# Will this change to a Trainium2 kernel pass its check?

The kernel runs 3 model parts in a row (siglip, confl, internlm) on the 8 cores of one Trainium2 chip. It is written with Tile and Bass and kept as a source tree under src/, which a build step joins into one file. The check builds it, runs it in the instruction-level simulator with the race detector on, and compares the outputs with a reference. The source before the change passes.

## The change

~~~diff
--- a/src/common/exchange.py
+++ b/src/common/exchange.py
@@ -1,6 +1,6 @@
 class Exchange:
     def __init__(self, cc):
-        self.cc, self.used = cc, 0
+        self.cc, self.used, self.credits = cc, 0, {}
     def _sem(self):
         self.used += 1
         return self.cc.sems[self.used - 1]
@@ -14,4 +14,16 @@
             recv.rearrange("p r f -> p (r f)"), send.rearrange("p s f -> p (s f)"), remote_sem=sem, rearrange="R p (S f) -> S p (R f)", sizes={"S": 8}
         )
         self.cc.wait_inc(sem, inc, acquire=[recv])
+    def grant(self, name, *buffers):
+        sem = self._sem()
+        signal = self.cc.remote_sem_update_broadcast(sem, release=[b[:] for b in buffers])
+        self.credits[name] = (sem, signal.ins.remote_sem_inc())
+    def claim(self, name):
+        if name in self.credits:
+            self.cc.wait_inc(*self.credits.pop(name), block_collective=True)
+    def centred(self, halls, rall, h, rs, hold=False):
+        self.claim("hall")
+        for every, mine in zip(halls, h):
+            self.gather(every[:], mine[:].rearrange("p k t -> p (k t)"))
+        self.gather(rall[:], rs, hold)
 
--- a/src/common/ffn.py
+++ b/src/common/ffn.py
@@ -26,6 +26,7 @@
                     nc.vector.tensor_tensor(ps, ps, rs[0:n], OP.mult).then_inc(dv, 1)
                     nc.scalar.wait_ge(dv, m + 1)
                     nc.scalar.activation(hid[m][0:n, :], A.f32(m, 512)[0:n], func, bias=bias[0:n, m : m + 1]).then_inc(ac, 1)
+    e.X.grant("hall", *halls, rs)
 def down(e, hid, width, w, send, recv):
     nc, A = e.nc, e.A
     pe, dv, ac = sems(e, "pe", "dv", "ac")
@@ -50,6 +51,7 @@
                     nc.vector.wait_ge(pe, j + 1)
                     nc.vector.tensor_copy(dst, src).then_inc(dv, 1)
                 m += 1
+        e.X.claim(f"recv{i}")
         e.X.scatter(recv[i][:], piece[:])
 def total(e, recv, scale, xb, outs, used):
     nc, c, A = e.nc, e.c, e.A
@@ -69,4 +71,6 @@
             for o in outs:
                 nc.vector.scalar_tensor_tensor(o[:, m : m + size, :], A.f32(bank[i], size, 64), scale, xb[:, m : m + size, :], op0=OP.mult, op1=OP.add).then_inc(dv, 1)
             m += size
+    for i, piece in enumerate(recv):
+        e.X.grant(f"recv{i}", piece)
 
--- a/src/confl/attn.py
+++ b/src/confl/attn.py
@@ -8,7 +8,7 @@
         self.pe, self.sem = sems(e, "fp", "fe")
     def __call__(self, i):
         nc, s, A = self.e.nc, self.e.cf, self.e.A
-        if i == 1:
+        if i == 3:
             ps = A.bf(5, 4, 2, DH)
             for t in range(4):
                 op = nc.tensor.transpose(ps[:, t, :, :].rearrange("p h e -> p (h e)"), s.vT[:, t * 128 : (t + 1) * 128], self.e.c.ident_b[:])
--- a/src/confl/ffn.py
+++ b/src/confl/ffn.py
@@ -13,11 +13,9 @@
 def normed(e, n, x, xm, src, hold=False):
     nc, s = e.nc, e.cf
     norm.center(e, x, xm, K, W, 1, [s.h0, s.h1], s.sq[:, :, 0:W], [1, 2], {"x": src, "sq": s.sq}, AF.Silu, 5)
-    for h, every in ((s.h0, s.hall0), (s.h1, s.hall1)):
-        e.X.gather(every[:], h[:].rearrange("p k t -> p (k t)"))
+    e.X.centred((s.hall0, s.hall1), s.rall, (s.h0, s.h1), e.c.rs[:, 0:W], hold)
     nc.gpsimd.tensor_scalar(s.xb[:], norm.spread(vec(s, f"b_{n}down"), W), 0.5, None, op0=OP.mult)
     nc.gpsimd.tensor_tensor(s.xb[:], s.xb[:], x, OP.add)
-    e.X.gather(s.rall[:], e.c.rs[:, 0:W], hold)
 def up_down(e, n, up, down):
     s, b = e.cf, COL2[f"b_{n}up"]
     hid = [s.hid0, s.hid1, s.hid2, s.hid3]
--- a/src/confl/qkv.py
+++ b/src/confl/qkv.py
@@ -19,9 +19,7 @@
 def normed(e):
     s = e.cf
     norm.center(e, s.xf, s.xm, K, W, 1, [s.h0, s.h1], s.sq[:, :, 0:W], [1, 2], {"x": [s.xf, s.xm], "sq": s.sq}, AF.Exp, 5)
-    for h, every in ((s.h0, s.hall0), (s.h1, s.hall1)):
-        e.X.gather(every[:], h[:].rearrange("p k t -> p (k t)"))
-    e.X.gather(s.rall[:], e.c.rs[:, 0:W])
+    e.X.centred((s.hall0, s.hall1), s.rall, (s.h0, s.h1), e.c.rs[:, 0:W])
     e.nc.gpsimd.memset(s.q0[64:128, :], 0.0)
     e.nc.gpsimd.memset(s.q1[0:64, :], 0.0)
 def qkv(e):
@@ -30,7 +28,7 @@
     order = ((1, "b_k", 1.0, s.qraw[:, 1, :]), (0, "b_q", SCALE, s.qraw[:, 0, :]), (2, "b_vln", 1.0, s.vT[:]))
     done = {
         (pe, 5): aps(s.wqkv, s.hall0, s.hall1, e.c.rotT, s.qraw) + banks(e, 3, 4, 5, 6, 7), (pe, 6): aps(e.c.ones_b) + banks(e, 2), (ac, 3): aps(s.qraw, s.vT, s.cols2) + banks(e, 3, 4, 5),
-        (dv, 6): aps(s.k), (dv, 9): aps(s.q0), (dv, 10): aps(s.rall, s.qraw, s.t1, s.t2, s.cos, s.sin, s.q1) + banks(e, 3, 4, 5, 6, 7),
+        (dv, 5): aps(s.k), (dv, 8): aps(s.q0), (dv, 9): aps(s.q1), (dv, 10): aps(s.rall, s.qraw, s.t1, s.t2, s.cos, s.sin) + banks(e, 3, 4, 5, 6, 7),
     }
     with e.tc.tile_critical(done=done):
         for half, hall in enumerate((s.hall0, s.hall1)):
@@ -40,11 +38,14 @@
                     op = nc.tensor.matmul(A.f32(3 + n, 8, 64), lhsT=lhsT, rhs=hall[:, :, k * 64 : (k + 1) * 64], start=half + k == 0, stop=half * k == 3)
                 if half:
                     op.then_inc(pe, 1)
-        for n, (i, b, scale, out) in enumerate(order):
+        def scaled(n, count):
+            i, b, scale, out = order[n]
             nc.vector.wait_ge(pe, n + 1)
             nc.vector.tensor_tensor(A.f32(3 + n, 8, 64), A.f32(3 + n, 8, 64), s.rall[:], OP.mult).then_inc(dv, 1)
-            nc.scalar.wait_ge(dv, n + 1)
+            nc.scalar.wait_ge(dv, count)
             nc.scalar.activation(out, A.f32(3 + n, 512), AF.Identity, bias=s.cols2[:, COL2[b] : COL2[b] + 1], scale=scale).then_inc(ac, 1)
+        scaled(0, 1)
+        scaled(1, 2)
         for n in range(2):
             i = 1 - n
             nc.tensor.wait_ge(ac, n + 1)
@@ -53,8 +54,10 @@
             nc.vector.tensor_tensor(s.t1[:, i, :], s.qraw[:, i, :], s.cos[:], OP.mult).then_inc(dv, 1)
             nc.vector.wait_ge(pe, 4 + n)
             nc.vector.tensor_tensor(s.t2[:, i, :], A.f32(6 + n, 512), s.sin[:], OP.mult).then_inc(dv, 1)
-            nc.vector.wait_ge(dv, 3 * n + 5)
+            nc.vector.wait_ge(dv, 3 * n + 4)
             for rows, out in ((slice(0, 64), s.q0), (slice(64, 128), s.q1)) if n else ((slice(0, 128), s.k),):
                 nc.vector.tensor_tensor(out[rows, :], s.t1[rows, i, :], s.t2[rows, i, :], OP.add).then_inc(dv, 1)
+        scaled(2, 10)
         busy(e, 2, 7).then_inc(pe, 1)
+    e.X.grant("hall", s.hall0, s.hall1, s.rall)
 
--- a/src/main.py
+++ b/src/main.py
@@ -31,7 +31,7 @@
     e.stream = Stream(e)
     with tc.manual_schedule():
         consts.build(e)
-        with tc.collective(replica_groups=[list(range(8))], shared_outs=[t[:] for t in arrivals], sems=30) as cc:
+        with tc.collective(replica_groups=[list(range(8))], shared_outs=[t[:] for t in arrivals], sems=42) as cc:
             e.X = Exchange(cc)
             run(e)
 
--- a/src/schedule.py
+++ b/src/schedule.py
@@ -80,6 +80,8 @@
     cf_ffn.second(e)
     cache.turn_keys(e, range(5, 8))
     cf_ffn.total(e)
+    e.stream.after(e.cf.recv2)
+    sg_ffn.store(e)
     cf_out.output(e)
     cf_out.turned(e)
     cache.turn_keys(e, range(8, 16))
@@ -92,8 +94,6 @@
     il_attn.scores(e)
     il_attn.mix(e)
     keep_warm(e, 7, 15)
-    e.stream.after(e.il.mall)
-    sg_ffn.store(e)
     il_out.output(e)
 def run(e):
     siglip(e)
--- a/src/siglip/norm_in.py
+++ b/src/siglip/norm_in.py
@@ -43,6 +43,6 @@
                 ps = A.bf(k // 2, 2, 4, 128)[:, k % 2, t, :]
                 op = nc.tensor.transpose(ps, xn[:, t, :, k], e.c.ident_b[:])
             if t < 3:
-                busy(e, 6, 4)
+                busy(e, 6, 2)
         op.then_inc(pe, 1)
 
--- a/src/siglip/proj.py
+++ b/src/siglip/proj.py
@@ -10,8 +10,6 @@
     used = {"src": [s.mixr, s.mixT], "x": [s.xb], "cols": [s.cols], "out": [s.x1], "copy": [s.xm]}
     proj.project(e, K, W, s.wo, s.xb, s.x1, s.xm, [0, 1, 2, 3, 4], used, recv=recv, bias=s.cols[:, 54:63], src=s.mixT)
     norm.center(e, s.x1, s.xm, K, W, 0, [s.h0, s.h1], s.sq, [6, 7], {"x": [s.x1, s.xm], "sq": s.sq}, AF.Gelu_apprx_tanh, 5)
-    for h, every in ((s.h0, s.hall0), (s.h1, s.hall1)):
-        e.X.gather(every[:], h[:].rearrange("p k t -> p (k t)"))
-    e.X.gather(s.rall[:], e.c.rs[:, 0:W])
+    e.X.centred((s.hall0, s.hall1), s.rall, (s.h0, s.h1), e.c.rs[:, 0:W])
     nc.gpsimd.tensor_tensor(s.xb[:], s.x1[:], norm.spread(s.cols[:, 45:54], W), OP.add)
 
~~~

## Review

The diff adds grant and claim credits to Exchange, draws more semaphores (30 becomes 42), and moves sg_ffn.store earlier. Starting from the Exchange calls in the diff, this grep over src asks which places gather, scatter, total or store, and in which file each one stands, so that the semaphores can be counted and each credit can be paired.

~~~text
$ grep -rnE 'X\.(gather|scatter|[a-z_]+)\(|ffn\.(up|down|total|store|second|normed)|def (total|down|up|store|normed|second|up_down)|stream\.after|_sem\(' src
src/schedule.py:22:    e.stream.after(e.sg.mixr)
src/schedule.py:29:    e.stream.after(e.sg.hall1)
src/schedule.py:34:    sg_ffn.up(e)
src/schedule.py:36:    sg_ffn.down(e)
src/schedule.py:39:    sg_ffn.total(e)
src/schedule.py:44:    e.stream.after(e.cf.hall1)
src/schedule.py:50:    cf_ffn.total(e)
src/schedule.py:54:    e.stream.after(e.cf.hall1)
src/schedule.py:63:    e.stream.after(e.cf.mixr)
src/schedule.py:78:    e.stream.after(e.cf.hall1)
src/schedule.py:80:    cf_ffn.second(e)
src/schedule.py:82:    cf_ffn.total(e)
src/schedule.py:95:    e.stream.after(e.il.mall)
src/schedule.py:96:    sg_ffn.store(e)
src/internlm/attn.py:69:    e.X.gather(s.mall[:], s.mixT[:])
src/internlm/out.py:12:    e.X.gather(s.yall[:], s.y2[:])
src/common/proj.py:62:def store(e, out, every):
src/common/ffn.py:6:def up(e, halls, rs, K, w, width, bias, func, hid, used):
src/common/ffn.py:29:def down(e, hid, width, w, send, recv):
src/common/ffn.py:53:        e.X.scatter(recv[i][:], piece[:])
src/common/ffn.py:54:def total(e, recv, scale, xb, outs, used):
src/common/exchange.py:4:    def _sem(self):
src/common/exchange.py:8:        sem = self._sem()
src/common/exchange.py:12:        sem = self._sem()
src/confl/attn.py:33:    e.X.scatter(s.mixr[:], s.mixs[:])
src/confl/ffn.py:13:def normed(e, n, x, xm, src, hold=False):
src/confl/ffn.py:17:        e.X.gather(every[:], h[:].rearrange("p k t -> p (k t)"))
src/confl/ffn.py:20:    e.X.gather(s.rall[:], e.c.rs[:, 0:W], hold)
src/confl/ffn.py:21:def up_down(e, n, up, down):
src/confl/ffn.py:26:def total(e):
src/confl/ffn.py:37:def second(e):
src/confl/qkv.py:13:    e.X.gather(s.halo[:, 1:9, :, :].rearrange("p r k t -> p r (k t)"), s.hs[:].rearrange("p k t -> p (k t)"))
src/confl/qkv.py:19:def normed(e):
src/confl/qkv.py:23:        e.X.gather(every[:], h[:].rearrange("p k t -> p (k t)"))
src/confl/qkv.py:24:    e.X.gather(s.rall[:], e.c.rs[:, 0:W])
src/confl/out.py:11:    e.X.gather(s.zall[:], s.yT[:].rearrange("p k t -> p (k t)"), hold=True)
src/confl/out.py:16:    e.X.gather(e.cf.yall[:], e.cf.yn[:])
src/confl/out.py:17:def store(e):
src/siglip/proj.py:14:        e.X.gather(every[:], h[:].rearrange("p k t -> p (k t)"))
src/siglip/proj.py:15:    e.X.gather(s.rall[:], e.c.rs[:, 0:W])
(46 lines in all)
~~~

The list showed Exchange uses in siglip, confl and internlm, and stream.after and store positions in src/schedule.py. From those lines this read asks in which order the phases run, what stands between cf_ffn.total and the old place of sg_ffn.store, and where stream.after takes cf tiles.

~~~text
$ cat -n src/schedule.py | sed -n '14,93p'
14	    il_load.rows(e)
15	    consts.edges(e)
16	    cf_load.weights_ffn1(e)
17	    sg_qkv.qkv(e)
18	    sg_attn.attention(e)
19	    sg_proj.residual_in(e)
20	    sg_ffn.prepare(e)
21	    keep_warm(e, 6, 18)
22	    e.stream.after(e.sg.mixr)
23	    cache.load_keys(e, range(0, 8))
24	    sg_proj.project(e)
25	    cf_load.vectors(e)
26	    il_load.vectors(e)
27	    cf_load.rotary(e)
28	    cf_ffn.prepare(e, "f1", e.cf.f1up, 6)
29	    e.stream.after(e.sg.hall1)
30	    cf_load.weights_qkv(e)
31	    cache.load_values(e, range(0, 2))
32	    cf_load.diagonals(e, range(0, 1))
33	    keep_warm(e, 7, 6)
34	    sg_ffn.up(e)
35	    cf_load.diagonals(e, range(1, 2))
36	    sg_ffn.down(e)
37	    cf_qkv.prepare(e)
38	    keep_warm(e, 6, 5)
39	    sg_ffn.total(e)
40	def confl(e):
41	    cf_ffn.norm_first(e)
42	    cf_load.diagonals(e, range(2, 5))
43	    keep_warm(e, 7, 22)
44	    e.stream.after(e.cf.hall1)
45	    cf_load.weights_out(e)
46	    il_load.angles(e)
47	    cf_ffn.first(e)
48	    cf_load.diagonals(e, range(5, 8))
49	    keep_warm(e, 6, 8)
50	    cf_ffn.total(e)
51	    cf_qkv.normed(e)
52	    cf_qkv.halo(e)
53	    keep_warm(e, 7, 18)
54	    e.stream.after(e.cf.hall1)
55	    cf_load.weights_pw1(e, 0)
56	    cf_load.weights_pw1(e, 1)
57	    cf_load.weights_pw2(e)
58	    cf_qkv.qkv(e)
59	    cf_attn.attention(e)
60	    cf_proj.window(e)
61	    keep_warm(e, 7, 6)
62	    cf_proj.project(e)
63	    e.stream.after(e.cf.mixr)
64	    cf_load.weights_ffn2(e)
65	    cache.load_keys(e, range(8, 16))
66	    conv.gate(e)
67	    il_load.weights_qkv(e)
68	    cache.load_values(e, range(2, 3))
69	    cf_ffn.prepare(e, "f2", e.cf.f2up, 0)
70	    conv.taps(e)
71	    conv.finish(e)
72	    cf_ffn.norm_second(e)
73	    cache.turn_keys(e, range(0, 5))
74	    keep_warm(e, 5, 6)
75	    sg_ffn.turned(e)
76	    sg_ffn.gather(e)
77	    il_qkv.merge(e, range(0, 8))
78	    e.stream.after(e.cf.hall1)
79	    cache.load_values(e, range(3, 4))
80	    cf_ffn.second(e)
81	    cache.turn_keys(e, range(5, 8))
82	    cf_ffn.total(e)
83	    cf_out.output(e)
84	    cf_out.turned(e)
85	    cache.turn_keys(e, range(8, 16))
86	def internlm(e):
87	    il_qkv.qkv(e)
88	    cf_out.gather(e)
89	    il_qkv.residual(e)
90	    cf_out.store(e)
91	    il_load.weights_out(e)
92	    il_attn.scores(e)
93	    il_attn.mix(e)
~~~

The schedule puts cf_ffn.second and cf_ffn.total at lines 80 to 82, sg_ffn.gather at 76 and cf_out.output and cf_out.turned at 83 and 84. The new store goes between 82 and 83, waiting on e.cf.recv2. From confl/ffn.py, named in the first list, this read asks what up_down passes for recv, how many pieces there are, and what total reads.

~~~text
$ cat -n src/confl/ffn.py | sed -n '1,45p'
1	from concourse import mybir
2	from src.common import ffn as f
3	from src.common import fold, norm
4	from src.confl.config import COL, COL2, FF, K, W
5	OP, AF = mybir.AluOpType, mybir.ActivationFunctionType
6	def vec(s, name, n=8):
7	    return s.cols[:, COL[name] : COL[name] + n]
8	def prepare(e, n, up, bank):
9	    s, b = e.cf, COL2[f"b_{n}up"]
10	    bias = s.cols2[:, b : b + 4]
11	    c = COL["b_" + n]
12	    fold.fold(e, up, K, [(0, FF, bias, 1.0, bias)], vec(s, "g_" + n), s.b16[:, c : c + 8], bank, {"b16": s.b16, "cols": [s.cols, s.cols2]})
13	def normed(e, n, x, xm, src, hold=False):
14	    nc, s = e.nc, e.cf
15	    norm.center(e, x, xm, K, W, 1, [s.h0, s.h1], s.sq[:, :, 0:W], [1, 2], {"x": src, "sq": s.sq}, AF.Silu, 5)
16	    for h, every in ((s.h0, s.hall0), (s.h1, s.hall1)):
17	        e.X.gather(every[:], h[:].rearrange("p k t -> p (k t)"))
18	    nc.gpsimd.tensor_scalar(s.xb[:], norm.spread(vec(s, f"b_{n}down"), W), 0.5, None, op0=OP.mult)
19	    nc.gpsimd.tensor_tensor(s.xb[:], s.xb[:], x, OP.add)
20	    e.X.gather(s.rall[:], e.c.rs[:, 0:W], hold)
21	def up_down(e, n, up, down):
22	    s, b = e.cf, COL2[f"b_{n}up"]
23	    hid = [s.hid0, s.hid1, s.hid2, s.hid3]
24	    f.up(e, [s.hall0, s.hall1], s.rall, K, up, FF, s.cols2[:, b : b + 4], AF.Silu, hid, [s.cols2])
25	    f.down(e, hid, FF, down, [s.send0, s.send1, s.send2], [s.recv0, s.recv1, s.recv2])
26	def total(e):
27	    s = e.cf
28	    f.total(e, [s.recv0, s.recv1, s.recv2], 0.5, s.xb, [s.xm, s.xf], [s.xb])
29	def norm_first(e):
30	    y = e.sg.yT
31	    normed(e, "f1", y[:, 0:8, :], y[:, 0:8, :], [y])
32	def first(e):
33	    up_down(e, "f1", e.cf.f1up, e.cf.f1down)
34	def norm_second(e):
35	    s = e.cf
36	    normed(e, "f2", s.xf[:], s.xm, [s.xf, s.xm], hold=True)
37	def second(e):
38	    up_down(e, "f2", e.cf.f2up, e.cf.f2down)
~~~

From the diff's grant and claim hunks, this read of common/ffn.py asks which engines read the halls and rs in up, which semaphores order them, which engine last reads recv in total, and what the tile_critical blocks declare as done for these tiles.

~~~text
$ cat -n src/common/ffn.py | sed -n '1,74p'
1	from concourse import mybir
2	from src.common.order import aps, banks, sems, table
3	OP, AF = mybir.AluOpType, mybir.ActivationFunctionType
4	def tiles(n):
5	    return [(a, min(128, n - a)) for a in range(0, n, 128)]
6	def up(e, halls, rs, K, w, width, bias, func, hid, used):
7	    nc, A = e.nc, e.A
8	    pe, dv, ac = sems(e, "pe", "dv", "ac")
9	    ms, cut = tiles(width), K // 2
10	    done = {
11	        (pe, len(ms)): aps(w, *halls) + banks(e, *range(len(ms))), (dv, len(ms)): aps(rs) + banks(e, *range(len(ms))),
12	        (ac, len(ms)): aps(*used) + banks(e, *range(len(ms))),
13	    }
14	    for m, t in enumerate(hid):
15	        done[(ac, m + 1)] = [*done.get((ac, m + 1), []), t[:]]
16	    with e.tc.tile_critical(done=done):
17	        for i, (a, b) in enumerate(((0, cut), (cut, K))):
18	            for m, (f, n) in enumerate(ms):
19	                ps = A.f32(m, 8, 64)[0:n]
20	                for k in range(a, b):
21	                    rhs = halls[i][:, :, (k - a) * 64 : (k - a + 1) * 64]
22	                    op = nc.tensor.matmul(ps, lhsT=w[:, k, f : f + n], rhs=rhs, start=k == 0, stop=k == K - 1)
23	                if i:
24	                    op.then_inc(pe, 1)
25	                    nc.vector.wait_ge(pe, m + 1)
26	                    nc.vector.tensor_tensor(ps, ps, rs[0:n], OP.mult).then_inc(dv, 1)
27	                    nc.scalar.wait_ge(dv, m + 1)
28	                    nc.scalar.activation(hid[m][0:n, :], A.f32(m, 512)[0:n], func, bias=bias[0:n, m : m + 1]).then_inc(ac, 1)
29	def down(e, hid, width, w, send, recv):
30	    nc, A = e.nc, e.A
31	    pe, dv, ac = sems(e, "pe", "dv", "ac")
32	    ks, m = tiles(width), 0
33	    for i, piece in enumerate(send):
34	        n = piece.shape[2] // 64
35	        bank = [(0 if i % 2 else 5) + j for j in range(n)]
36	        done = {
37	            (pe, n): aps(w, *hid) + banks(e, *bank),
38	            (dv, (n + 1) // 2): aps(piece) + banks(e, *bank[0::2]), (ac, n // 2): aps(piece) + banks(e, *bank[1::2]),
39	        }
40	        with e.tc.tile_critical(done=done):
41	            for j in range(n):
42	                for k, (_, rows) in enumerate(ks):
43	                    op = nc.tensor.matmul(A.f32(bank[j], 512), lhsT=w[0:rows, k, m * 128 : (m + 1) * 128], rhs=hid[k][0:rows, :], start=k == 0, stop=k == len(ks) - 1)
44	                op.then_inc(pe, 1)
45	                dst, src = piece[:, :, j * 64 : (j + 1) * 64], A.f32(bank[j], 8, 64)
46	                if j % 2:
47	                    nc.scalar.wait_ge(pe, j + 1)
48	                    nc.scalar.copy(dst, src).then_inc(ac, 1)
49	                else:
50	                    nc.vector.wait_ge(pe, j + 1)
51	                    nc.vector.tensor_copy(dst, src).then_inc(dv, 1)
52	                m += 1
53	        e.X.scatter(recv[i][:], piece[:])
54	def total(e, recv, scale, xb, outs, used):
55	    nc, c, A = e.nc, e.c, e.A
56	    pe, dv, ac = sems(e, "pe", "dv", "ac")
57	    bank, n = [3, 4, 0][: len(recv)], len(recv)
58	    done = {(pe, n): aps(c.ident_b, *recv) + banks(e, *bank), (dv, len(outs) * n): aps(*outs[1:], *used) + banks(e, *bank), (ac, 1): aps(c.scrap)}
59	    done.setdefault((dv, len(outs) * (n - 1) + 1), []).extend(aps(outs[0]))
60	    with e.tc.tile_critical(done=done):
61	        table(e, AF.Sqrt).then_inc(ac, 1)
62	        m = 0
63	        for i, piece in enumerate(recv):
64	            size = piece.shape[2] // 64
65	            for r in range(8):
66	                op = nc.tensor.matmul(A.f32(bank[i], size * 64), lhsT=c.ident_b[:], rhs=piece[:, r, :], start=r == 0, stop=r == 7)
67	            op.then_inc(pe, 1)
68	            nc.vector.wait_ge(pe, i + 1)
69	            for o in outs:
70	                nc.vector.scalar_tensor_tensor(o[:, m : m + size, :], A.f32(bank[i], size, 64), scale, xb[:, m : m + size, :], op0=OP.mult, op1=OP.add).then_inc(dv, 1)
71	            m += size
~~~

In up the tensor engine reads the halls and vector reads rs; in total the tensor engine reads each recv, and the done tables carry these. What grant adds on top depends on gather, scatter and hold, so this read of the Exchange file in the diff asks how each of them takes its semaphore and waits.

~~~text
$ cat -n src/common/exchange.py | sed -n '1,18p'
1	class Exchange:
2	    def __init__(self, cc):
3	        self.cc, self.used = cc, 0
4	    def _sem(self):
5	        self.used += 1
6	        return self.cc.sems[self.used - 1]
7	    def gather(self, every, mine, hold=False):
8	        sem = self._sem()
9	        inc = self.cc.remote_dma_broadcast_einops(every, mine, remote_sem=sem, repeat="R p f -> S p R f")
10	        self.cc.wait_inc(sem, inc, acquire=[every], block_collective=hold)
11	    def scatter(self, recv, send):
12	        sem = self._sem()
13	        inc = self.cc.remote_dma_broadcast_einops(
14	            recv.rearrange("p r f -> p (r f)"), send.rearrange("p s f -> p (s f)"), remote_sem=sem, rearrange="R p (S f) -> S p (R f)", sizes={"S": 8}
15	        )
16	        self.cc.wait_inc(sem, inc, acquire=[recv])
~~~

Both up and total showed their readers, which leaves the meaning of the new calls open. From the names in the diff, this grep of the library asks where remote_sem_update_broadcast, block_collective, remote_sem_inc, wait_inc and the collective's checks are defined.

~~~text
$ grep -rnE 'remote_sem_update_broadcast|block_collective|remote_sem_inc|def wait_inc|shared_outs|def collective' lib/concourse
(library or docs, not printed)
~~~

Exchange takes a fresh semaphore per call and waits with acquire. The library grep pointed to lib/concourse/open_sends.py line 656, a message naming block_collective. Hazards so far: the final hall and recv credits are never claimed, the semaphore count may be short of 42, the V transpose moved, store moved, qkv counts. What does that check demand of sends and waits?

~~~text
$ cat -n lib/concourse/open_sends.py | sed -n '600,678p'
(library or docs, not printed)
~~~

Those lines hold a refusal about descriptor-ring resets and sends that count on their own local_sem, and did not speak of unclaimed credits. The earlier library grep also pointed to lib/concourse/tile.py line 607, which speaks of block_collective and a token. What do a collective's sends, wait_inc and releases order?

~~~text
$ cat -n lib/concourse/tile.py | sed -n '585,664p'
(library or docs, not printed)
~~~

The library lines showed that a collective keeps its ready signal, transfers and wait markers in program order on the Pool queue, and that sems are ring slots; they did not show the end of a collective. From the diff's recv2, stream.after and sems=42: where are these defined and placed, and how many pieces does siglip's recv have?

~~~text
$ grep -rnE 'class Stream|def after|recv[0-9]|recv =|sems=|X\.scatter|\brall\b|arrivals|wait_ge\(ac, n|def store|sg\.yall|sg\.out' src
src/main.py:25:    arrivals = [getattr(s, n) for s in (e.sg, e.cf) for n in ("mixr", "hall0", "hall1", "rall", "recv0", "recv1", "recv2", "yall")] + [e.cf.halo, e.cf.zall, e.il.mall, e.il.yall]
src/main.py:34:        with tc.collective(replica_groups=[list(range(8))], shared_outs=[t[:] for t in arrivals], sems=30) as cc:
src/common/proj.py:62:def store(e, out, every):
src/common/stream.py:2:class Stream:
src/common/stream.py:23:    def after(self, tile):
src/common/ffn.py:53:        e.X.scatter(recv[i][:], piece[:])
src/confl/attn.py:33:    e.X.scatter(s.mixr[:], s.mixs[:])
src/confl/plan.py:34:    "rall": (ACT + 18432, [128, 8, W], F32),
src/confl/ffn.py:20:    e.X.gather(s.rall[:], e.c.rs[:, 0:W], hold)
src/confl/ffn.py:24:    f.up(e, [s.hall0, s.hall1], s.rall, K, up, FF, s.cols2[:, b : b + 4], AF.Silu, hid, [s.cols2])
src/confl/ffn.py:25:    f.down(e, hid, FF, down, [s.send0, s.send1, s.send2], [s.recv0, s.recv1, s.recv2])
src/confl/ffn.py:28:    f.total(e, [s.recv0, s.recv1, s.recv2], 0.5, s.xb, [s.xm, s.xf], [s.xb])
src/confl/qkv.py:24:    e.X.gather(s.rall[:], e.c.rs[:, 0:W])
src/confl/qkv.py:33:        (dv, 6): aps(s.k), (dv, 9): aps(s.q0), (dv, 10): aps(s.rall, s.qraw, s.t1, s.t2, s.cos, s.sin, s.q1) + banks(e, 3, 4, 5, 6, 7),
src/confl/qkv.py:45:            nc.vector.tensor_tensor(A.f32(3 + n, 8, 64), A.f32(3 + n, 8, 64), s.rall[:], OP.mult).then_inc(dv, 1)
src/confl/qkv.py:50:            nc.tensor.wait_ge(ac, n + 1)
src/confl/qkv.py:52:            nc.vector.wait_ge(ac, n + 1)
src/confl/out.py:17:def store(e):
src/siglip/proj.py:9:    recv = s.mixr[:].rearrange("p r f -> p (r f)")
src/siglip/proj.py:15:    e.X.gather(s.rall[:], e.c.rs[:, 0:W])
src/siglip/attn.py:48:    e.X.scatter(s.mixr[:], s.mixs[:])
src/siglip/plan.py:27:    "rall": (ACT + 5760, [128, 8, W], F32),
src/siglip/ffn.py:14:    f.up(e, [s.hall0, s.hall1], s.rall, K, s.wup, FF, s.cols[:, 63:68], AF.Gelu_apprx_tanh, hid, [s.cols])
src/siglip/ffn.py:17:    hid, recv = [s.hid0, s.hid1, s.hid2, s.hid3, s.hid4], [s.recv0, s.recv1, s.recv2]
src/siglip/ffn.py:21:    f.total(e, [s.recv0, s.recv1, s.recv2], 1.0, s.xb, [s.yT], [s.xb])
src/siglip/ffn.py:26:    e.X.gather(e.sg.yall[:], e.sg.yn[:])
src/siglip/ffn.py:27:def store(e):
src/siglip/ffn.py:28:    proj.store(e, e.outs[0], e.sg.yall)
src/siglip/qkv.py:22:                nc.tensor.wait_ge(ac, n)
~~~

siglip and confl each have three recv pieces, all listed in arrivals; four hall grants and nine recv grants are made; the hall grant after f2 up at schedule line 80 and three recv grants at line 82 have no later claim. From the awaited field in lib/concourse/tile.py, what happens to a slot whose increments no wait_inc announces?

~~~text
$ grep -rnE '\.awaited|never (announced|waited|awaited)|(no|without a|without) wait_inc|not announced|unannounced|nothing waits|no wait (announces|on)|left (over|behind) on|stale|nobody waits|end of the kernel|kernel'"'"'s end' lib/concourse/tile.py
(library or docs, not printed)
~~~

Those lines showed awaited and owed flags near lines 385 to 411, 892 and 2142, and no refusal of an unannounced slot, so the four unclaimed credits and the 42 slots stay open. Within the same lib/concourse/tile.py: what limits how many slots the ring may hold?

~~~text
$ grep -rnE 'collective semaphores|ring (has|size|holds)|slots (left|are left|at)|collective_sem(s|aphores)?\b.*[0-9]|COLLECTIVE_|unannounced|next run|end of the (program|context|function|collective|body)|too many|no more than|at most [0-9]+|clears? (the|all|its)|(reset|clear)_?(the_)?sem' lib/concourse/tile.py
(library or docs, not printed)
~~~

The lines named a lane limit, NUM_COLLECTIVE_SEM_LANES, without its value, and did not show the end-of-kernel treatment; both points stay open. From the diff's attn hunk, this read asks whether moving the V transpose from step 1 to step 3 keeps vT, bank 5 and the fp and fe counts in order.

~~~text
$ cat -n src/confl/attn.py | sed -n '1,60p'
1	from src.common import attn
2	from src.common.order import aps, banks, sems
3	from src.confl.config import DH, PAD, WW
4	class Fill:
5	    v_ready = 1
6	    def __init__(self, e):
7	        self.e = e
8	        self.pe, self.sem = sems(e, "fp", "fe")
9	    def __call__(self, i):
10	        nc, s, A = self.e.nc, self.e.cf, self.e.A
11	        if i == 1:
12	            ps = A.bf(5, 4, 2, DH)
13	            for t in range(4):
14	                op = nc.tensor.transpose(ps[:, t, :, :].rearrange("p h e -> p (h e)"), s.vT[:, t * 128 : (t + 1) * 128], self.e.c.ident_b[:])
15	            op.then_inc(self.pe, 1)
16	            nc.scalar.wait_ge(self.pe, 1)
17	            nc.scalar.copy(s.v[:, :, :, 0:DH], ps).then_inc(self.sem, 1)
18	def attention(e):
19	    nc, s = e.nc, e.cf
20	    nc.gpsimd.memset(s.v[:, :, :, DH : DH + 1], 1.0)
21	    nc.gpsimd.memset(s.PT[:, :, :, 0:PAD], 1.0)
22	    nc.gpsimd.memset(s.PT[:, :, :, 512 + PAD :], 1.0)
23	    q, k = [s.q0[:], s.q1[:]], [s.k[:], s.k[:]]
24	    fill = Fill(e)
25	    def send(h, n):
26	        return [(0, WW, s.mixs[0:WW, 4 * n : 4 * n + 4, h * DH : (h + 1) * DH])]
27	    windows = [(4 + w // 4, w % 4, 4, 64 * w, WW) for w in range(8)]
28	    tensors = {
29	        "qk": [s.q0, s.q1, s.k], "small": s.small, "send": [s.mixs],
30	        "fill": {(fill.pe, 1): aps(s.vT, e.c.ident_b) + banks(e, 5), (fill.sem, 1): aps(s.v) + banks(e, 5)},
31	    }
32	    attn.attention(e, "cf_attn", q, k, s.v, s.P, s.PT, s.small[:, 0:8], s.small[:, 16:32], send, DH, PAD, windows, fill, tensors)
33	    e.X.scatter(s.mixr[:], s.mixs[:])
~~~

The attn lines put the V transpose and its fp and fe counts in one step, with bank 5 and vT in the done table, but did not show the step at which the first reader of V stands. Among the open points are that reader, the lane limit, and the end treatment of four unclaimed grants. Does the check accept unclaimed grants?

## Verdict

1. The change adds hall and recv credits, delays the V scaling and its transpose, and moves sg_ffn.store. Before, each Exchange semaphore had one send and one wait_inc (src/common/exchange.py:7-16).
2. qkv counts: the K and Q scalings give dv 1 and 2, then t1, t2 and k give 3 to 5, Q's t1 and t2 give 6 and 7, q0 is 8, q1 is 9, V is 10. The new waits 4 and 7 and the done entries agree. Closed by the diff.
3. V: src/confl/attn.py:11-17 keeps transpose, copy and counts together and line 30 declares vT, v and bank 5. The first reader of V was not read, so a tensor-queue deadlock is open but unlikely.
4. Slots: siglip likely uses 8 exchanges, confl 19 and internlm 2; with 4 hall and 9 recv grants this makes 42. The lane limit was not read; open.
5. Store: it moves behind cf_ffn.total (src/schedule.py:82), after the gather at line 76. Stream.after and proj.store were not read; open, likely harmless.
6. Credits: siglip and f1 grants are claimed later. The hall grant after f2 up (schedule line 80) and the three recv grants after its total (line 82) have no claim, since the later gathers do not use centred or down. Their remote increments meet no wait before the collective in src/main.py:34 ends. The end treatment was not read; this weighs most, likely a semaphore race.

Forecast: semaphore race.

## The check

~~~text
tile_stack_siglip_confl_internlm.py: 36 modules, 1549 lines
E   concourse.bass_interp.WorkerRaceCondition: Worker process crashed during simulation: 1 (exit code 1), 3 (exit code 1), 5 (exit code 1), 6 (exit code 1), 7 (exit code 1), 8 (exit code 1)
E   Worker 1 raised bass_rust.SemaphoreRace: Pool (I-6568) clears semaphore 174:collective_31_88 from 16 to 0 but is not ordered after these increments of it, which may then land after it:
E     core 1 (I-3255) (incremented it to 2)
E     core 0 (I-3255) (incremented it to 4)
E     core 7 (I-3255) (incremented it to 6)
E     core 4 (I-3255) (incremented it to 8)
E     core 5 (I-3255) (incremented it to 10)
E     core 2 (I-3255) (incremented it to 12)
E     core 3 (I-3255) (incremented it to 14)
E     core 6 (I-3255) (incremented it to 16)
E   (The other workers' errors are in this exception's `raised`, and on stderr.)
1 failed
~~~

## Finding the cause

The check answered that the unclaimed grants do not pass: Pool's I-6568 clears semaphore 174, collective_31_88, unordered after increments by I-3255 on eight cores. From that name and that instruction, which semaphores do the other workers' errors in check.log name?

~~~text
$ grep -rnE 'I-3255|I-6568|clears semaphore|SemaphoreRace|collective_3[0-9]' check.log
29:bass_rust.SemaphoreRace: Pool (I-6568) clears semaphore 174:collective_31_88 from 16 to 0 but is not ordered after these increments of it, which may then land after it:
51:bass_rust.SemaphoreRace: Pool (I-6568) clears semaphore 174:collective_31_88 from 16 to 0 but is not ordered after these increments of it, which may then land after it:
73:bass_rust.SemaphoreRace: Pool (I-6568) clears semaphore 174:collective_31_88 from 16 to 0 but is not ordered after these increments of it, which may then land after it:
95:bass_rust.SemaphoreRace: Pool (I-6568) clears semaphore 174:collective_31_88 from 16 to 0 but is not ordered after these increments of it, which may then land after it:
117:bass_rust.SemaphoreRace: Pool (I-6568) clears semaphore 174:collective_31_88 from 16 to 0 but is not ordered after these increments of it, which may then land after it:
(63 lines in all)
~~~

The race message names a clear on Pool, and the collective is opened at line 34 of src/main.py as the earlier grep showed. From that line this read asks what stands between run(e) and the end of the collective, and where a wait for remaining credits could be placed.

~~~text
$ cat -n src/main.py | sed -n '18,45p'
18	def tile_stack_siglip_confl_internlm_kernel(tc, ins, outs):
19	    nc = tc.nc
20	    e = Env()
21	    e.tc, e.nc, e.ins, e.outs = tc, nc, ins, outs
22	    e.A = Arena(nc)
23	    e.c, e.sg, e.cf = e.A.place_all(consts.PLAN), e.A.place_all(SG_PLAN, "sg_"), e.A.place_all(CF_PLAN, "cf_")
24	    e.il = e.A.place_all(IL_PLAN, "il_")
25	    arrivals = [getattr(s, n) for s in (e.sg, e.cf) for n in ("mixr", "hall0", "hall1", "rall", "recv0", "recv1", "recv2", "yall")] + [e.cf.halo, e.cf.zall, e.il.mall, e.il.yall]
26	    e.il.KT, e.il.V = [getattr(e.il, f"KT{c}") for c in range(16)], [getattr(e.il, f"V{c}") for c in range(4)]
27	    e.il.w = [getattr(e.il, f"w{k}") for k in range(8)]
28	    e.il.stats = [e.il.small]
29	    e.cf.diag = [getattr(e.cf, f"diag{k}") for k in range(8)]
30	    allocate(e)
31	    e.stream = Stream(e)
32	    with tc.manual_schedule():
33	        consts.build(e)
34	        with tc.collective(replica_groups=[list(range(8))], shared_outs=[t[:] for t in arrivals], sems=42) as cc:
35	            e.X = Exchange(cc)
36	            run(e)
~~~

To count slots up to collective_31 from the message, the complete list of Exchange uses is needed, and the first list was cut at 40 lines. In src as changed, in which files and lines do gather, scatter, grant, claim and centred stand?

~~~text
$ grep -rnE 'X\.(gather|scatter|grant|claim|centred)|self\.(gather|claim)\(|credits' src
src/internlm/attn.py:69:    e.X.gather(s.mall[:], s.mixT[:])
src/internlm/out.py:12:    e.X.gather(s.yall[:], s.y2[:])
src/common/ffn.py:29:    e.X.grant("hall", *halls, rs)
src/common/ffn.py:54:        e.X.claim(f"recv{i}")
src/common/ffn.py:55:        e.X.scatter(recv[i][:], piece[:])
src/common/ffn.py:75:        e.X.grant(f"recv{i}", piece)
src/common/exchange.py:3:        self.cc, self.used, self.credits = cc, 0, {}
src/common/exchange.py:20:        self.credits[name] = (sem, signal.ins.remote_sem_inc())
src/common/exchange.py:22:        if name in self.credits:
src/common/exchange.py:23:            self.cc.wait_inc(*self.credits.pop(name), block_collective=True)
src/common/exchange.py:25:        self.claim("hall")
src/common/exchange.py:27:            self.gather(every[:], mine[:].rearrange("p k t -> p (k t)"))
src/common/exchange.py:28:        self.gather(rall[:], rs, hold)
src/confl/attn.py:33:    e.X.scatter(s.mixr[:], s.mixs[:])
src/confl/ffn.py:16:    e.X.centred((s.hall0, s.hall1), s.rall, (s.h0, s.h1), e.c.rs[:, 0:W], hold)
src/confl/qkv.py:13:    e.X.gather(s.halo[:, 1:9, :, :].rearrange("p r k t -> p r (k t)"), s.hs[:].rearrange("p k t -> p (k t)"))
src/confl/qkv.py:22:    e.X.centred((s.hall0, s.hall1), s.rall, (s.h0, s.h1), e.c.rs[:, 0:W])
src/confl/qkv.py:62:    e.X.grant("hall", s.hall0, s.hall1, s.rall)
src/confl/out.py:11:    e.X.gather(s.zall[:], s.yT[:].rearrange("p k t -> p (k t)"), hold=True)
src/confl/out.py:16:    e.X.gather(e.cf.yall[:], e.cf.yn[:])
src/siglip/proj.py:13:    e.X.centred((s.hall0, s.hall1), s.rall, (s.h0, s.h1), e.c.rs[:, 0:W])
src/siglip/attn.py:48:    e.X.scatter(s.mixr[:], s.mixs[:])
src/siglip/ffn.py:26:    e.X.gather(e.sg.yall[:], e.sg.yn[:])
~~~

The complete list shows claims only in centred and at src/common/ffn.py line 54, and main.py ends the collective right after run(e). Counted over the schedule, slot 31 is the hall grant after f2 up. Does claiming the credits left after run(e), on Pool inside the collective, order their increments before the clears?

The message names Pool's clear of slot collective_31 and increments by I-3255 on eight cores. Counted from 0 in schedule order: siglip's scatter 0, gathers 1-3, hall grant 4, scatters 5-7, recv grants 8-10; f1 takes 11-20; qkv 21-23, halo 24, hall grant 25, attention scatter 26; f2 gathers 27-29, siglip yall gather 30, and the hall grant after f2 up 31. That grant (src/common/ffn.py:29) has no later claim, because the hall credit is claimed in centred, which does not run again; the claim at ffn.py:54 does run again, in the down that follows, but takes recv credits. No Pool wait orders the eight increments before the clear that follows the collective. The three recv grants of the last total (ffn.py:75) are likewise unclaimed. The added grant lines set it off.

~~~diff
--- a/src/main.py
+++ b/src/main.py
@@ -34,4 +34,6 @@
         with tc.collective(replica_groups=[list(range(8))], shared_outs=[t[:] for t in arrivals], sems=42) as cc:
             e.X = Exchange(cc)
             run(e)
+            for name in list(e.X.credits):
+                e.X.claim(name)
 
~~~

The four left credits, hall and recv0 to recv2, are waited on by Pool before its clears, so the SemaphoreRace on collective_31 should go away and the check likely passes. The waits stand behind all other work, so they likely cost little time.

~~~text
tile_stack_siglip_confl_internlm.py: 36 modules, 1551 lines
Relative error of output 0 in the simulator: 3.685e-03
Relative error of output 1 in the simulator: 5.426e-03
Relative error of output 2 in the simulator: 6.665e-03
1 passed
~~~

## Why

Exchange.grant broadcasts an increment to a fresh semaphore, and Exchange.claim holds the wait_inc for it. The hall grant after the second confl up (src/common/ffn.py:29) and the recv0, recv1 and recv2 grants after the last total (line 75) had no later claim. Counted from 0 in schedule order, that hall grant takes slot 31, and the check reported a SemaphoreRace: Pool clears collective_31_88, unordered after increments from eight cores. With the remaining credits claimed after run(e) in src/main.py, the check passed. The message names one slot and the patch waits on four, so the runs do not isolate whether the recv grants alone would fail.

In these runs, the version with four grants lacking a wait_inc failed, and the versions where each gather, scatter and grant present had its own wait_inc passed.

Read before the verdict: src/schedule.py:14-93, src/confl/ffn.py:1-45, src/common/ffn.py:1-74, src/common/exchange.py:1-18, lib/concourse/open_sends.py:600-678, lib/concourse/tile.py:585-664, src/confl/attn.py:1-60.
